# Will this change to a Trainium2 kernel pass its check?

The kernel runs 3 model parts in a row (fastc, vitl, phimoe) on the 8 cores of one Trainium2 chip. It is written with Tile and Bass and kept as a source tree under src/, which a build step joins into one file. The check builds it, runs it in the instruction-level simulator with the race detector on, and compares the outputs with a reference. The source before the change passes.

## The change

~~~diff
--- a/src/vitl/attn.py
+++ b/src/vitl/attn.py
@@ -1,6 +1,8 @@
 from src.common.attend import Shape, attend
 from src.common.base import BF, F32, P, Alu
-from src.common.exchange import scatter
+from src.common.exchange import Opened, scatter
+from src.common.rank0 import ARMS, route
+from src.common.base import CORES, POOL
 from src.common.project import down
 from src.vitl import config as C
 from src.vitl.plan import ATTN_OUT as OUT
@@ -17,9 +19,21 @@
         value=lambda h, i: v[:, i, 1 + 65 * h : 66 + 65 * h], row=None,
         values=lambda out: out[:, 1:129].rearrange("p (h e) -> p h e", h=2), sums=lambda out: out[:, 0:130:129], tiles=[q, k, v, mixed, env.bv], first=[],
     )
+    mine = keep.tile("v_mine", [P, 8, P], BF)
+    probe = keep.tile("v_probe", [1, 8, 16], BF)
+    opened = Opened(kit, [mine[:], probe[:]], 8)
     attend(kit, shape, zone, lambda j: [(mixed[:, j, :], slice(0, P))], env.bv[:])
-    mine = keep.tile("v_mine", [P, 8, P], BF)
-    scatter(kit, [(mine[:], "p R c", mixed[:], "p S c")])
+    scatter(kit, [(mine[:], "p R c", mixed[:], "p S c")], opened=opened)
+    cc = opened.cc
+    for arm in kit.tc.SwitchCoreId([POOL], n=ARMS):
+        rank = arm.logical % CORES
+        if rank:
+            way = route(arm.logical)
+            cc.remote_dma(probe[:, rank, :], mixed[0:1, 7, 0:16], remote_sem=cc.sems[rank], pid=way.peer_pid, routing_id=way.peer_routing_id, dma_engine_mask=way.peer_dma_mask)
+        else:
+            for r in (1, 2, 3, 4, 5, 6, 7):
+                cc.wait_inc(cc.sems[r], route(arm.logical + r).peer_dma_mask.bit_count(), acquire=[probe[:, r, :]], block_collective=True)
+    opened.close()
     meanwhile()
     env.stream.arrival(mine, mine[0:1, 0, 0:1])
     env.stream.cap = "vpast"
~~~

## Review

The diff replaces a plain scatter with an explicit Opened, and adds a probe DMA from each of ranks 1 to 7 and seven waits on rank 0, in src/vitl/attn.py. Where are Opened, scatter and opened defined and used across src/, and which other kernels pass an opened value?

~~~text
$ grep -rnE 'Opened|opened' src
src/vitl/layer.py:45:        self.opened = meet(self.kit, [self.full[:, :, C.PIECES[piece]]], stream=f"y1{piece}")
src/vitl/layer.py:53:        collect(kit, [(lambda r: full[:, r, cols], full[:, :, cols], y1[:, cols])], then=store, engines=(POOL, SP), opened=self.opened)
src/vitl/qkv.py:2:from src.common.exchange import Opened, scatter
src/vitl/qkv.py:25:    opened = Opened(kit, [env.q[:], env.k[:], recv], 3)
src/vitl/qkv.py:41:        scatter(kit, [((env.q if n == "q" else env.k)[:], "p R c", sends[n][:], "p S c")], opened=opened)
src/vitl/qkv.py:51:    scatter(kit, [(recv, "p R c", send[:], "p S c")], opened=opened)
src/common/rank0.py:4:from src.common.exchange import Opened
src/common/rank0.py:9:    return Opened(kit, wholes, sets, alternate_barrier_sems=True, stream=stream)
src/common/rank0.py:10:def collect(kit, *sets, then=None, engines=(POOL,), stream=None, opened=None):
src/common/rank0.py:11:    opened = opened or meet(kit, [whole for moves in sets for _, whole, _ in moves], len(sets), stream)
src/common/rank0.py:12:    cc = opened.cc
src/common/rank0.py:29:    opened.close()
src/common/rank0.py:30:def share(kit, source, whole, part, opened):
src/common/rank0.py:31:    cc, (sem,) = opened.cc, opened.cc.sems
src/common/rank0.py:43:    opened.close()
src/common/exchange.py:3:class Opened:
src/common/exchange.py:12:def scatter(kit, *sets, opened=None):
src/common/exchange.py:13:    _run(kit, sets, "rearrange", opened)
src/common/exchange.py:14:def gather(kit, *sets, opened=None):
src/common/exchange.py:15:    _run(kit, sets, "repeat", opened)
src/common/exchange.py:16:def _run(kit, sets, form, opened):
src/common/exchange.py:17:    opened = opened or Opened(kit, [move[0] for moves in sets for move in moves], len(sets))
src/common/exchange.py:18:    cc = opened.cc
src/common/exchange.py:20:        sem, total = opened.next(), 0
src/common/exchange.py:25:    if not opened.left:
src/common/exchange.py:26:        opened.close()
src/phimoe/last.py:2:from src.common.exchange import Opened, scatter
src/phimoe/last.py:12:        self.opened = meet(kit, [self.normed[:]])
src/phimoe/last.py:17:        share(kit, 7, self.normed[:], mine[:], self.opened)
src/phimoe/last.py:22:        self.opened = Opened(kit, [self.parts[:]])
src/phimoe/last.py:51:        scatter(kit, [(self.parts[:], "p R c", part[:].rearrange("p a s k c -> p (a s) (k c)"), "p S c")], opened=self.opened)
src/fastc/layer.py:69:    opened = meet_mixed(kit, env, arena.right.restart())
src/fastc/layer.py:82:    x = attention(kit, env, x, arena.left.restart(), arena.right, before, meanwhile, opened)
src/fastc/attn.py:4:from src.common.exchange import Opened, scatter
src/fastc/attn.py:15:    opened = Opened(kit, [env.window[:], env.rest[:]], 2)
src/fastc/attn.py:18:    return opened
src/fastc/attn.py:19:def attention(kit, env, tiles, zone, keep, before, meanwhile, opened):
src/fastc/attn.py:45:    scatter(kit, [move(window[:], mb, EDGE, P)], opened=opened)
src/fastc/attn.py:47:    scatter(kit, [move(rest[:, :, 4:44], ma, 0, 32), move(rest[:, :, 0:4], mb, EDGE + P, P), move(rest[:, :, 44:], mb, 0, P)], opened=opened)
src/fastc/qkv.py:2:from src.common.exchange import Opened, scatter
(44 lines in all)
~~~

Opened and _run are in src/common/exchange.py lines 3 to 26; src/common/rank0.py also builds one with alternate_barrier_sems. How does Opened count semaphores, what does next() hand out, and which wait does _run issue on it?

~~~text
$ cat -n src/common/exchange.py | sed -n '1,50p'
1	from src.common.base import CORES
2	GROUP = [list(range(CORES))]
3	class Opened:
4	    def __init__(self, kit, buffers, sets=1, **options):
5	        self.context = kit.tc.collective(replica_groups=GROUP, sems=sets, shared_outs=buffers, **options)
6	        self.cc, self.left = self.context.__enter__(), sets
7	    def next(self):
8	        self.left -= 1
9	        return self.cc.sems[len(self.cc.sems) - self.left - 1]
10	    def close(self):
11	        self.context.__exit__(None, None, None)
12	def scatter(kit, *sets, opened=None):
13	    _run(kit, sets, "rearrange", opened)
14	def gather(kit, *sets, opened=None):
15	    _run(kit, sets, "repeat", opened)
16	def _run(kit, sets, form, opened):
17	    opened = opened or Opened(kit, [move[0] for moves in sets for move in moves], len(sets))
18	    cc = opened.cc
19	    for moves in sets:
20	        sem, total = opened.next(), 0
21	        for dst, dst_dims, src, src_dims, *sizes in moves:
22	            sizes = {"R": CORES, "S": CORES} | (sizes[0] if sizes else {})
23	            total += cc.remote_dma_broadcast_einops(dst, src, remote_sem=sem, sizes=sizes, **{form: f"R {src_dims} -> S {dst_dims}"})
24	        cc.wait_inc(sem, total, acquire=[move[0] for move in moves])
25	    if not opened.left:
26	        opened.close()
~~~

The grep showed that src/common/rank0.py lines 10 to 43 hold collect and share, and the diff imports ARMS and route from that file. How do these send to a peer, which engine arms are used, and how is the wait count written?

~~~text
$ cat -n src/common/rank0.py | sed -n '1,50p'
1	from concourse.libnrt import ArmIdentity
2	from concourse.replica_groups import get_cc_xor_peer_info
3	from src.common.base import CORES, POOL
4	from src.common.exchange import Opened
5	ARMS = 128
6	def route(logical, to=0):
7	    return get_cc_xor_peer_info(logical, logical % CORES ^ to)
8	def meet(kit, wholes, sets=1, stream=None):
9	    return Opened(kit, wholes, sets, alternate_barrier_sems=True, stream=stream)
10	def collect(kit, *sets, then=None, engines=(POOL,), stream=None, opened=None):
11	    opened = opened or meet(kit, [whole for moves in sets for _, whole, _ in moves], len(sets), stream)
12	    cc = opened.cc
13	    for arm in kit.tc.SwitchCoreId(list(engines), n=ARMS):
14	        rank = arm.logical % CORES
15	        if not rank:
16	            cc.wait_entry_barrier(synchronizes=[])
17	        for sem, moves in zip(cc.sems, sets):
18	            if rank:
19	                way = route(arm.logical)
20	                for place, _, part in moves:
21	                    cc.remote_dma(place(rank), part, remote_sem=sem, pid=way.peer_pid, routing_id=way.peer_routing_id, dma_engine_mask=way.peer_dma_mask)
22	            else:
23	                chip = [ArmIdentity(k, n=ARMS).logical for k in range(ARMS)]
24	                mates = [core for core in chip if core // CORES == arm.logical // CORES and core % CORES]
25	                count = len(moves) * sum(route(core).peer_dma_mask.bit_count() for core in mates)
26	                cc.wait_inc(sem, count, acquire=[whole for _, whole, _ in moves])
27	        if then and not rank:
28	            then()
29	    opened.close()
30	def share(kit, source, whole, part, opened):
31	    cc, (sem,) = opened.cc, opened.cc.sems
32	    for arm in kit.tc.SwitchCoreId([POOL], n=ARMS):
33	        rank = arm.logical % CORES
34	        if rank == source:
35	            for to in range(CORES):
36	                if to != source:
37	                    way = route(arm.logical, to)
38	                    cc.remote_dma(whole, part, remote_sem=sem, pid=way.peer_pid, routing_id=way.peer_routing_id, dma_engine_mask=way.peer_dma_mask)
39	            kit.nc.gpsimd.tensor_copy(whole, part)
40	        else:
41	            cc.wait_entry_barrier(synchronizes=[])
42	            cc.wait_inc(sem, route(arm.logical - rank + source, rank).peer_dma_mask.bit_count(), acquire=[whole])
43	    opened.close()
~~~

The diff changes src/vitl/attn.py around its lines 17 to 30, and the grep showed no Opened there before. Where do keep, mixed and zone come from, and what follows the scatter?

~~~text
$ cat -n src/vitl/attn.py | sed -n '1,60p'
1	from src.common.attend import Shape, attend
2	from src.common.base import BF, F32, P, Alu
3	from src.common.exchange import scatter
4	from src.common.project import down
5	from src.vitl import config as C
6	from src.vitl.plan import ATTN_OUT as OUT
7	ORDER = [("fill", 0), ("neg", 0), ("pv", 0), ("fill", 1), ("put", 0), ("back", 0), ("put", 1)]
8	def attention(kit, env, y0, zone, keep, meanwhile):
9	    nc, q, k, v = kit.nc, env.q, env.k, env.v
10	    part = lambda h: slice(C.E * h, C.E * h + C.E)
11	    mixed = keep.tile("v_mixed", [P, 8, P], BF)
12	    halves = lambda lo, hi: [[(0, lo, hi), (1, lo, hi)]]
13	    shape = Shape(
14	        name="va", heads=[0, C.E], q_tiles=8, k_tiles=8, scale=0.125, order=ORDER, early=[], warm=0,
15	        fills=halves(0, 512) + halves(512, 1024), stacks=[[(0, range(4)), (1, range(4))], [(0, range(4, 8)), (1, range(4, 8))]],
16	        q=lambda h, j: q[part(h), j, :], raw=lambda h, j: q[part(h), j, :], keys=lambda h, lo, hi: k[part(h)].rearrange("p r c -> p (r c)")[:, lo:hi], k=lambda h, i: k[part(h), i, :],
17	        value=lambda h, i: v[:, i, 1 + 65 * h : 66 + 65 * h], row=None,
18	        values=lambda out: out[:, 1:129].rearrange("p (h e) -> p h e", h=2), sums=lambda out: out[:, 0:130:129], tiles=[q, k, v, mixed, env.bv], first=[],
19	    )
20	    attend(kit, shape, zone, lambda j: [(mixed[:, j, :], slice(0, P))], env.bv[:])
21	    mine = keep.tile("v_mine", [P, 8, P], BF)
22	    scatter(kit, [(mine[:], "p R c", mixed[:], "p S c")])
23	    meanwhile()
24	    env.stream.arrival(mine, mine[0:1, 0, 0:1])
25	    env.stream.cap = "vpast"
26	    env.stream.refill()
27	    x = keep.tile("v_x1", [P, C.D], F32)
28	    for s in range(2):
29	        w = env.stream.get(f"vo{s}")[:].rearrange("p (k n) -> p k n", k=8)
30	        y = kit.arena.bank(f"vo_y{s}", [P, 512], F32, OUT[s])
31	        down(kit, [([y[:]], None)], lambda c, _: mine[:, c, :], lambda c: w[:, c, :], 8, env.row_o[:, s * 512 : (s + 1) * 512])
32	        nc.vector.tensor_tensor(out=x[:, s * 512 : (s + 1) * 512], in0=y[:], in1=y0[:], op=Alu.add)
33	    env.stream.done("vo0", "vo1")
34	    env.stream.refill()
35	    return x
~~~

The lines read show next() gives sems[0] to scatter and leaves sems[1] to sems[7] for the seven senders, and Opened passes sems=8 to tc.collective. Where does lib define collective, wait_inc, block_collective and the entry barrier?

~~~text
$ grep -rnE 'def collective|def wait_inc|block_collective|def wait_entry_barrier|alternate_barrier_sems|class .*Collective|def remote_dma' lib/concourse
(library or docs, not printed)
~~~

In src/vitl/attn.py keep supplies mixed and now mine and probe ahead of attend; those lines do not show where keep lies. Which arenas does the layer hand to attention, and what does meanwhile do after the scatter? The path comes from the grep line src/vitl/layer.py:45.

~~~text
$ cat -n src/vitl/layer.py | sed -n '1,75p'
1	from src.common.base import BF, POOL, SP, P, Act, Env
2	from src.common.consts import fill_bias, first_rows, load_column, load_row, zero_rows
3	from src.common.rank0 import collect, meet
4	from src.common.warm import load_table, spread_row
5	from src.vitl import config as C
6	from src.vitl.attn import attention
7	from src.vitl.mlp import mlp, start
8	from src.vitl.qkv import qkv
9	from src.vitl.weights import columns
10	def settle(kit, const):
11	    env = Env()
12	    first_rows(kit)
13	    env.row_o = zero_rows(kit, const, "v_row_o", C.D)
14	    return env
15	def prepare(kit, env, stream, const, temp):
16	    nc, ins = kit.nc, kit.ins
17	    env.stream = stream
18	    env.cols = columns(kit).load(const, temp, 7, nc.gpsimd)
19	    fill_bias(env.row_o, ins["vitl_b_o"], nc.gpsimd)
20	    env.row_down = load_row(kit, const, "v_row_down", ins["vitl_b_down"], nc.gpsimd)
21	    env.bv = load_column(kit, const, "v_bv", ins["vitl_b_v"], nc.gpsimd)
22	def run(kit, env, y0, rest, publish, meanwhile, beside, keys):
23	    arena = kit.arena
24	    keep = arena.right.restart()
25	    qkv(kit, env, y0, arena.left.restart(), keep, rest)
26	    env.stream.arrival(env.v, env.v[0:1, 0, 2:3])
27	    env.stream.extra(keys, arena.keep.part(0, 8 * 1024))
28	    env.stream.refill(upto="vl4")
29	    publish()
30	    def at_exchange():
31	        load_table(kit, Act.Silu)
32	        env.b_down = arena.rows.tile("v_b_down", [P, C.D], BF, at=8704)
33	        spread_row(kit, env.b_down[:], env.row_down, 6, "b_down")
34	        meanwhile()
35	    x = attention(kit, env, y0, arena.left.restart(), keep, at_exchange)
36	    send, steps = beside(x)
37	    start(kit, env, x, arena.left.restart(), send)
38	    env.stream.cap = "vu6"
39	    full = arena.ring.tile("y1_full", [P, 8, C.D], BF, at=8 * 1024)
40	    mlp(kit, env, arena.left, arena.keep, steps, Publisher(kit, full))
41	class Publisher:
42	    def __init__(self, kit, full):
43	        self.kit, self.full = kit, full
44	    def meet(self, piece):
45	        self.opened = meet(self.kit, [self.full[:, :, C.PIECES[piece]]], stream=f"y1{piece}")
46	    def store(self, y1, piece):
47	        cols = C.PIECES[piece]
48	        self.kit.nc.sync.dma_start(out=self.kit.outs[1][0:P, cols], in_=y1[:, cols])
49	    def send(self, y1, piece):
50	        kit, nc, full, cols = self.kit, self.kit.nc, self.full, C.PIECES[piece]
51	        rows = kit.outs[1][:, :].rearrange("(r p) c -> p r c", p=P)
52	        store = lambda: nc.sync.dma_start(out=rows[:, 1:8, cols], in_=full[:, 1:8, cols])
53	        collect(kit, [(lambda r: full[:, r, cols], full[:, :, cols], y1[:, cols])], then=store, engines=(POOL, SP), opened=self.opened)
~~~

The grep points to lib/concourse/tile.py line 603 for TileCollectiveContext and line 727 for wait_inc, and the layer passes arena.right as keep and arena.left as zone. What does a blocking wait do, and how are a slot's semaphores cleared and protected from a later collective's sends?

~~~text
$ cat -n lib/concourse/tile.py | sed -n '603,682p'
(library or docs, not printed)
~~~

The class text begins at lib/concourse/tile.py line 603, and the grep put wait_inc at lines 727 to 806 of that file. Which later or earlier instructions does the wait hold, and what does block_collective=True change about the semaphore and its clear?

~~~text
$ cat -n lib/concourse/tile.py | sed -n '727,806p'
(library or docs, not printed)
~~~

The text of wait_inc says that a dependent placed after the join of a branch waits for the largest count announced by any arm, and its code calls _refuse_a_slot_in_two_hands; the lines read do not give the ring size. Where are the ring slots and _refuse_a_slot_in_two_hands in tile.py?

~~~text
$ grep -rnE '_refuse_a_slot_in_two_hands|two_hands|collective_sem_ring|num_collective_sem|NUM_COLLECTIVE|collective_sems|collective_ring|ring slots?|slots of the ring' lib/concourse/tile.py
(library or docs, not printed)
~~~

The first grep listed src/phimoe/last.py lines 12 and 22 as keeping an Opened in self.opened for use at lines 17 and 51, which may stay open across the changed code. When is that meet made, and how far from its share?

~~~text
$ cat -n src/phimoe/last.py | sed -n '1,54p'
1	from src.common.base import BF, F32, P, Act, Alu
2	from src.common.exchange import Opened, scatter
3	from src.common.rank0 import meet, share
4	from src.phimoe import config as C
5	from src.vitl.config import SLOPE
6	from src.phimoe.plan import LAST_UP as UP, LAST_DOWN as DOWN, LAST_TOTAL as TOTAL
7	KC = 8
8	class Last:
9	    def __init__(self, kit, env, vit, big, small):
10	        self.kit, self.env, self.vit, self.big, self.small = kit, env, vit, big, small
11	        self.normed = big.tile("l_normed", [P, KC, C.B], BF, at=0)
12	        self.opened = meet(kit, [self.normed[:]])
13	    def send(self, h):
14	        kit, nc = self.kit, self.kit.nc
15	        mine = self.small.tile("l_mine", [P, KC, C.B], BF)
16	        nc.vector.tensor_copy(mine[:], h[:, :, P - C.B :])
17	        share(kit, 7, self.normed[:], mine[:], self.opened)
18	        self.env.stream.arrival(self.normed, self.normed[0:1, 0, 0:1])
19	    def keep(self, x):
20	        kit, nc = self.kit, self.kit.nc
21	        self.parts = self.big.tile("l_parts", [P, 8, KC * C.MINE], BF, at=4096)
22	        self.opened = Opened(kit, [self.parts[:]])
23	        self.x = self.small.tile("l_x", [P, KC * P], BF)
24	        nc.vector.tensor_scalar(out=self.x[:], in0=x[:], scalar1=SLOPE, scalar2=None, op0=Alu.mult)
25	    def up(self):
26	        kit, nc = self.kit, self.kit.nc
27	        w = self.env.stream.get("vu0")[:].rearrange("p (k n) -> p k n", k=8)
28	        pre = kit.arena.bank("l_pre", [P, 4, C.B], F32, UP)
29	        for m in range(4):
30	            for c in range(KC):
31	                nc.tensor.matmul(pre[:, m, :], lhsT=w[:, c, m * P : (m + 1) * P], rhs=self.normed[:, c, :], start=c == 0, stop=c == KC - 1)
32	        self.hid = self.small.tile("l_hid", [P, 4, C.B], BF)
33	        self.env.stream.done("vu0")
34	        for m in range(4):
35	            nc.scalar.activation(out=self.hid[:, m, :], in_=pre[:, m, :], func=Act.Silu, scale=SLOPE, bias=self.vit.bias[:, m : m + 1])
36	    def down(self):
37	        kit, nc, env = self.kit, self.kit.nc, self.env
38	        halves = [env.stream.get(key)[:].rearrange("p (k n) -> p k n", k=8) for key in ("vl0", "vr0")]
39	        out = kit.arena.bank("l_down", [P, KC, C.B], F32, DOWN)
40	        for c in range(KC):
41	            cols = slice(c * P, (c + 1) * P)
42	            nc.tensor.matmul(out[:, c, :], lhsT=self.x[:, cols], rhs=env.only7[:], start=True, stop=False)
43	            for k in range(4):
44	                w = halves[c // 4][:, k, c % 4 * P : (c % 4 + 1) * P]
45	                nc.tensor.matmul(out[:, c, :], lhsT=w, rhs=self.hid[:, k, :], start=False, stop=k == 3)
46	        part = self.small.tile("l_part", [P, 4, 2, KC, C.MINE], BF)
47	        halves = out[:].rearrange("p k (s c) -> p s k c", s=2)
48	        nc.vector.tensor_scalar(out=part[:, 0, :, :, :], in0=halves, scalar1=1.0 / SLOPE, scalar2=None, op0=Alu.mult)
49	        flat = part[:].rearrange("p a s k c -> p a (s k c)")
50	        nc.vector.tensor_copy(flat[:, 1:4, :], flat[:, 0:1, :].to_broadcast([P, 3, 2 * KC * C.MINE]))
51	        scatter(kit, [(self.parts[:], "p R c", part[:].rearrange("p a s k c -> p (a s) (k c)"), "p S c")], opened=self.opened)
52	        env.stream.arrival(self.parts, self.parts[0:1, 0, 0:1])
53	        env.stream.cap = None
54	    def total(self):
~~~

The lines read show Last.__init__ opening a one-slot meet at src/phimoe/last.py line 12, closed by share at line 17; they do not show when these run. Where do Last and send stand in src/phimoe/layer.py?

~~~text
$ cat -n src/phimoe/layer.py | sed -n '20,80p'
20	    nc, ident = kit.nc, kit.ident
21	    env.stream = stream
22	    env.cols = columns(kit).load(const, temp, 6, nc.gpsimd)
23	    env.mean, env.ones32 = const.tile("p_mean", [P, P], BF), const.tile("p_ones16", [C.MINE, P], F32)
24	    nc.gpsimd.memset(env.mean[:], 1.0 / 1024)
25	    nc.gpsimd.memset(env.ones32[:], 1.0)
26	    env.ident32 = const.tile("p_ident16", [C.MINE, C.MINE], F32)
27	    nc.gpsimd.tensor_copy(env.ident32[:], ident[0 : C.MINE, 0 : C.MINE])
28	    flags, flag = temp.tile("p_flags", [P, 2, 8], F32), const.tile("p_flag", [P, 2], F32)
29	    nc.gpsimd.memset(flags[:], 0.0)
30	    nc.gpsimd.memset(flags[:, 0, 7:8], 1.0)
31	    nc.gpsimd.memset(flags[:, 1, 0:2], 1.0)
32	    nc.gpsimd.tensor_copy(flag[:], flags[:, :, bass.ds(kit.pid, 1)])
33	    env.only7, env.first2 = const.tile("p_only7", [P, C.B], BF), const.tile("p_first2", [P, P], BF)
34	    nc.gpsimd.tensor_scalar(out=env.only7[:], in0=ident[:, P - C.B :], scalar1=flag[:, 0:1], scalar2=None, op0=Alu.mult)
35	    nc.gpsimd.tensor_scalar(out=env.first2[:], in0=ident[:], scalar1=flag[:, 1:2], scalar2=None, op0=Alu.mult)
36	def turn_keys(kit, env):
37	    nc = kit.nc
38	    env.keys = kit.arena.rows.restart().tile("p_keys", [P, C.MINE, C.S + 1], BF)
39	    past = env.stream.get("kpast")[:].rearrange("p (n e) -> p n e", e=P)
40	    for i in range(C.MINE // 2):
41	        out = kit.arena.bank(f"kt{i}", [P, 2, C.S], F32, (2, 3, 4, 5, 0, 1)[i % 6])
42	        for k in range(2):
43	            for s in range(2):
44	                nc.tensor.matmul(out[:, k, s * P : (s + 1) * P], lhsT=past[:, 4 * i + 2 * k + s, :], rhs=kit.ident[:], start=True, stop=True)
45	        nc.vector.tensor_copy(env.keys[:, 2 * i : 2 * i + 2, 0 : C.S], out[:])
46	    env.stream.done("kpast")
47	def beside_mlp(kit, env, vit, x):
48	    arena = kit.arena
49	    low, big, small = arena.right.part(0, 10 * 1024), arena.right.part(14400, 8 * 1024), arena.keep.part(0, 12 * 1024)
50	    late = arena.right.part(10 * 1024, 4 * 1024)
51	    keys, env.y1 = env.keys, low.tile("l_y1", [P, 8, C.MINE], BF)
52	    last, norm, qkv = Last(kit, env, vit, big, small), Norm(kit, env, small), Qkv(kit, env, small)
53	    attn, end = Attention(kit, env, late, small), Finish(kit, env, big, small)
54	    return last.send, {
55	        0: [lambda: last.keep(vit.xb)],
56	        2: [attn.clear],
57	        5: [last.up],
58	        7: [last.down],
59	        13: [last.total],
60	        14: [norm.center],
61	        15: [norm.scale],
62	        16: [end.clear],
63	        17: [norm.apply],
64	        18: [lambda: qkv.project(norm.h, range(0, 3))],
65	        19: [lambda: qkv.project(norm.h, range(3, 5)), lambda: qkv.value(norm.h)],
66	        20: [lambda: qkv.rotate(keys, attn.diagonal())],
67	        21: [lambda: attn.scores(keys)],
68	        24: [attn.turn],
69	        25: [lambda: attn.mix(qkv.v)],
70	        28: [lambda: end.product(attn.mixed, range(0, 8))],
71	        29: [lambda: end.product(attn.mixed, range(8, 16)), end.send],
72	        64: [end.total],
73	    }
~~~

The grep in tile.py gave line 2137 for the two-hands refusal and lines 2038, 2042 and 2111 on the ring, but not the code around them. What condition raises the refusal, and how does the ring hand out slots?

~~~text
$ cat -n lib/concourse/tile.py | sed -n '2095,2174p'
(library or docs, not printed)
~~~

The lines of tile.py read last show that a wait on a slot handed out by the ring is refused when a later taker, not on another path, has already been awaited, or when an earlier such holder waited on the slot after this one took it; src/phimoe/layer.py shows that beside_mlp places big at arena.right offset 14400. The ring size, Arena's tile release, the sizes in qkv and the reads of x in start were not read and stay open. Does the 256-byte probe push v_x1 into l_normed, and how does that end?

## Verdict

1. The change puts v_mine and a new v_probe (8 * 16 * 2 = 256 bytes) in keep, which is arena.right restarted (src/vitl/layer.py:24, 35), ahead of attend, and takes eight slots.
2. Counts: next() gives sems[0] to scatter (exchange.py:7-9). Each rank r from 1 to 7 sends once on sems[r], and rank 0 waits for that route's engine count; different slots do not mix. The arms may announce different counts on one slot: what depends on it inside an arm awaits that arm's count, and what depends on it past the join awaits the highest of the arms' counts (tile.py:756-760). These lines close the count hazard.
3. Barrier: all cores send in scatter before the arms, and rank 0 waits after its own send, so no send of that set stands behind a blocking wait. The new sends read mixed, which is written by then.
4. Slots: no wait of an older holder was seen in between; the ring size is unread, so this is open.
5. Memory weighs most. v_x1 (attn.py:27) follows v_probe, so it moves up 256 bytes. beside_mlp places big at right offset 14400 with l_normed at its start (phimoe/layer.py:49, last.py:11), likely just where v_x1 ended before. v_x1 likely now reaches into l_normed.
6. layer.py:36 runs beside(x), which makes l_normed and its ready signal, before start reads x at line 37. The slot of l_normed then waits for the release of v_x1, whose readers come later, likely behind the exchange that needs that signal. Arena's release rule and start are unread, so a bad read or data race remains possible; deadlock is judged likeliest.

Forecast: deadlock.

## The check

~~~text
tile_stack_fastc_vitl_phimoe.py: 41 modules, 1733 lines
E   concourse.bass_interp.DeadlockException: Deadlock detected!
E   Tile w34_4272 (needed by I-5989, InstRemoteWaitInc from src/common/stream.py:30) is waiting for a slot of tag 'offset=72704 bytes=8192 bufs=1 align_bytes=32' of pool 'sbuf' (bufs=1); all of that tag's slots are held by w20_1850.
E   Tile w35_4350 (needed by I-5995, InstRemoteWaitInc from src/common/stream.py:30) is waiting for a slot of tag 'offset=80896 bytes=8192 bufs=1 align_bytes=32' of pool 'sbuf' (bufs=1); all of that tag's slots are held by w21_1855.
E   Tile w36_4382 (needed by I-6000, InstRemoteWaitInc from src/common/stream.py:30) is waiting for a slot of tag 'offset=89088 bytes=8192 bufs=1 align_bytes=32' of pool 'sbuf' (bufs=1); all of that tag's slots are held by w22_2119.
E   Tile w37_4387 (needed by I-6005, InstRemoteWaitInc from src/common/stream.py:30) is waiting for a slot of tag 'offset=97280 bytes=8192 bufs=1 align_bytes=32' of pool 'sbuf' (bufs=1); all of that tag's slots are held by w23_2125.
E   Tile w38_4415 (needed by I-6010, InstRemoteWaitInc from src/common/stream.py:30) is waiting for a slot of tag 'offset=105472 bytes=8192 bufs=1 align_bytes=32' of pool 'sbuf' (bufs=1); all of that tag's slots are held by w24_2131.
E   Tile w39_4502 (needed by I-6015, InstRemoteWaitInc from src/common/stream.py:30) is waiting for a slot of tag 'offset=113664 bytes=8192 bufs=1 align_bytes=32' of pool 'sbuf' (bufs=1); all of that tag's slots are held by w25_2136.
E   Tile w40_4541 (needed by I-6020, InstRemoteWaitInc from src/common/stream.py:30) is waiting for a slot of tag 'offset=121856 bytes=8192 bufs=1 align_bytes=32' of pool 'sbuf' (bufs=1); all of that tag's slots are held by w26_2410.
E   Tile w41_4671 (needed by I-6025, InstRemoteWaitInc from src/common/stream.py:30) is waiting for a slot of tag 'offset=130048 bytes=8192 bufs=1 align_bytes=32' of pool 'sbuf' (bufs=1); all of that tag's slots are held by w27_2416.
E   Tile l_normed_3742 (needed by I-3743, InstRemoteDMABroadcastHostgenTriggerAnt from src/common/exchange.py:6) is waiting for a slot of tag 'offset=186432 bytes=512 bufs=1 align_bytes=32' of pool 'sbuf' (bufs=1); live tiles on the bytes of that tag's free slots: v_x1_3707.
E   If the tiles on a line above must be live at the same time, raise bufs= for their tag or give some of them another tag.
E   If tiles on the same bytes must be live at the same time, give one of them other bytes, for example with offset= or a larger ring window.
Core 0 deadlocked waiting for tile slot w34_4272 (space=SB, bytes=1048576, tag=Some("offset=72704 bytes=8192 bufs=1 align_bytes=32_sbuf_95")) in I-5989
Core 0 deadlocked waiting for tile slot w35_4350 (space=SB, bytes=1048576, tag=Some("offset=80896 bytes=8192 bufs=1 align_bytes=32_sbuf_95")) in I-5995
Core 0 deadlocked waiting for tile slot w36_4382 (space=SB, bytes=1048576, tag=Some("offset=89088 bytes=8192 bufs=1 align_bytes=32_sbuf_95")) in I-6000
Core 0 deadlocked waiting for tile slot w37_4387 (space=SB, bytes=1048576, tag=Some("offset=97280 bytes=8192 bufs=1 align_bytes=32_sbuf_95")) in I-6005
Core 0 deadlocked waiting for tile slot w38_4415 (space=SB, bytes=1048576, tag=Some("offset=105472 bytes=8192 bufs=1 align_bytes=32_sbuf_95")) in I-6010
Core 0 deadlocked waiting for tile slot w39_4502 (space=SB, bytes=1048576, tag=Some("offset=113664 bytes=8192 bufs=1 align_bytes=32_sbuf_95")) in I-6015
Core 0 deadlocked waiting for tile slot w40_4541 (space=SB, bytes=1048576, tag=Some("offset=121856 bytes=8192 bufs=1 align_bytes=32_sbuf_95")) in I-6020
Core 0 deadlocked waiting for tile slot w41_4671 (space=SB, bytes=1048576, tag=Some("offset=130048 bytes=8192 bufs=1 align_bytes=32_sbuf_95")) in I-6025
Core 0 deadlocked waiting for tile slot l_normed_3742 (space=SB, bytes=65536, tag=Some("offset=186432 bytes=512 bufs=1 align_bytes=32_sbuf_95")) in I-3743
(cores stuck: [0]; every core's waits and its program are in check.log)
1 failed
~~~

## Finding the cause

The check answers the last question: l_normed waits for bytes held by v_x1, and the scheduler reports a deadlock. Where is the arena with its tile, part and restart methods?

~~~text
$ grep -rnE 'class Arena|class Zone|def restart|def part|def tile|right ?=|\.right\b|at=' src
src/main.py:15:def tile_stack_fastc_vitl_phimoe_kernel(tc, ins, outs):
src/vitl/layer.py:24:    keep = arena.right.restart()
src/vitl/layer.py:32:        env.b_down = arena.rows.tile("v_b_down", [P, C.D], BF, at=8704)
src/vitl/layer.py:39:    full = arena.ring.tile("y1_full", [P, 8, C.D], BF, at=8 * 1024)
src/vitl/mlp.py:19:    y1 = keep.tile("y1", [P, C.D], BF, at=12 * 1024)
src/schedule.py:23:        env = fastc.begin(kit, stream, arena.const, arena.right)
src/schedule.py:27:            others.extend((vitl.settle(kit, arena.const), phimoe.settle(kit, arena.const, arena.right)))
src/schedule.py:29:            vitl.prepare(kit, others[0], stream, arena.const, arena.right)
src/schedule.py:30:            phimoe.prepare(kit, others[1], stream, arena.const, arena.right)
src/common/arena.py:6:class Zone:
src/common/arena.py:9:    def tile(self, name, shape, dtype, at=None):
src/common/arena.py:19:    def restart(self, at=0):
src/common/arena.py:22:    def part(self, start, size):
src/common/arena.py:25:class Arena:
src/common/stream.py:53:    return zone.tile(f"w{name}", [P, SLOT], BF, at=at)
src/phimoe/layer.py:49:    low, big, small = arena.right.part(0, 10 * 1024), arena.right.part(14400, 8 * 1024), arena.keep.part(0, 12 * 1024)
src/phimoe/layer.py:50:    late = arena.right.part(10 * 1024, 4 * 1024)
src/phimoe/last.py:11:        self.normed = big.tile("l_normed", [P, KC, C.B], BF, at=0)
src/phimoe/last.py:21:        self.parts = self.big.tile("l_parts", [P, 8, KC * C.MINE], BF, at=4096)
src/phimoe/finish.py:10:        self.every = self.big.tile("p_every_o", [P, 8, C.KC * N], BF, at=4096)
src/phimoe/finish.py:36:        y2 = self.big.tile("p_y2", [C.B, C.D], BF, at=0)
src/fastc/layer.py:61:    hooks = (lambda: (env.first.turn(), prepare_qkv(kit, env, arena.const, arena.right)),)
src/fastc/layer.py:63:    behind = lambda: settle(kit, env, arena.const, arena.keep, arena.right)
src/fastc/layer.py:69:    opened = meet_mixed(kit, env, arena.right.restart())
src/fastc/layer.py:71:    env.diag = Diagonals(kit, arena.right, env.cols)
src/fastc/layer.py:82:    x = attention(kit, env, x, arena.left.restart(), arena.right, before, meanwhile, opened)
src/fastc/layer.py:84:    x = ffn(kit, env, "f2", x, C.OWNED, C.OWN, OWN_PARTS, arena.right.restart(), arena.keep)
~~~

The output places v_x1 on the bytes of l_normed, and v_x1 comes from keep, which qkv fills first at src/vitl/layer.py line 25. Which tiles does src/vitl take from keep, in what order and with which sizes, and where is x read after beside(x)?

~~~text
$ grep -rnE 'keep\.tile|\.tile\(|def start|\bx\[|send\(' src/vitl
src/vitl/layer.py:32:        env.b_down = arena.rows.tile("v_b_down", [P, C.D], BF, at=8704)
src/vitl/layer.py:39:    full = arena.ring.tile("y1_full", [P, 8, C.D], BF, at=8 * 1024)
src/vitl/layer.py:49:    def send(self, y1, piece):
src/vitl/mlp.py:8:def start(kit, env, x, zone, send):
src/vitl/mlp.py:10:    env.h = normed(kit, zone, NORM, [lambda: x[:]], [[(ALL, ALL, ALL)]], P, C.KC, lambda c: cols("g_m", c), lambda c: cols("b_m", c), C.EPS, "vm", idle=((12, 7),))
src/vitl/mlp.py:11:    env.bias = zone.tile("vm_bias", [P, 32], F32)
src/vitl/mlp.py:14:    send(env.h)
src/vitl/mlp.py:15:    env.xb = zone.tile("vm_xb", [P, C.D], F32)
src/vitl/mlp.py:16:    nc.vector.tensor_tensor(out=env.xb[:], in0=x[:], in1=env.b_down[:], op=Alu.add)
src/vitl/mlp.py:19:    y1 = keep.tile("y1", [P, C.D], BF, at=12 * 1024)
src/vitl/mlp.py:20:    hid = zone.tile("vm_hid", [P, 32, P], BF)
src/vitl/mlp.py:56:        publisher.send(y1, 0)
src/vitl/mlp.py:62:        publisher.send(y1, 1)
src/vitl/mlp.py:69:        publisher.send(y1, 2)
src/vitl/attn.py:13:    mixed = keep.tile("v_mixed", [P, 8, P], BF)
src/vitl/attn.py:22:    mine = keep.tile("v_mine", [P, 8, P], BF)
src/vitl/attn.py:23:    probe = keep.tile("v_probe", [1, 8, 16], BF)
src/vitl/attn.py:41:    x = keep.tile("v_x1", [P, C.D], F32)
src/vitl/attn.py:46:        nc.vector.tensor_tensor(out=x[:, s * 512 : (s + 1) * 512], in0=y[:], in1=y0[:], op=Alu.add)
src/vitl/qkv.py:10:    z = zone.tile("v_z", [P, 512], BF)
src/vitl/qkv.py:16:    h = zone.tile("v_h", [P, C.KC, P], BF)
src/vitl/qkv.py:22:    env.q, env.k, env.v = keep.tile("vq", [P, 8, P], BF), keep.tile("vk", [P, 8, P], BF), keep.tile("vv", [P, 8, SLOT], BF)
src/vitl/qkv.py:29:        sends[n] = zone.tile("s_" + n, [P, 8, P], BF)
src/vitl/qkv.py:43:    send = zone.tile("s_v", [P, 8, P], BF)
~~~

These lines answer that x is read at src/vitl/mlp.py line 16, after send at line 14, and that keep holds vq, vk, vv, v_mixed, v_mine, v_probe, v_x1 in order. How does Zone in src/common/arena.py treat at=, alignment and the cursor, and how large are the zones?

~~~text
$ cat -n src/common/arena.py | sed -n '1,60p'
1	KB = 1024
2	SLOTS, SLOT_BYTES = 14, 8 * KB
3	PLAN = (("const", 12 * KB), ("rows", 11 * KB), ("ring", SLOTS * SLOT_BYTES), ("keep", 14 * KB), ("left", 19 * KB), ("right", 23 * KB))
4	BANK = 2 * KB
5	SIZE = {"dt.bfloat16": 2, "dt.float32": 4}
6	class Zone:
7	    def __init__(self, pool, name, start, size):
8	        self.pool, self.name, self.start, self.size, self.used, self.most = pool, name, start, size, 0, 0
9	    def tile(self, name, shape, dtype, at=None):
10	        width = SIZE[str(dtype)]
11	        for n in shape[1:]:
12	            width *= n
13	        at = self.used if at is None else at
14	        end = at + (width + 31) // 32 * 32
15	        assert end <= self.size, f"zone {self.name}: {name} ends at {end} of {self.size}"
16	        self.used = max(self.used, end)
17	        self.most = max(self.most, self.used)
18	        return self.pool.tile(list(shape), dtype, name=name, offset=self.start + at)
19	    def restart(self, at=0):
20	        self.used = at
21	        return self
22	    def part(self, start, size):
23	        assert start + size <= self.size
24	        return Zone(self.pool, f"{self.name}+{start}", self.start + start, size)
25	class Arena:
26	    def __init__(self, sbuf, psum):
27	        self.psum, self.zones, at = psum, {}, 0
28	        for name, size in PLAN:
29	            self.zones[name] = Zone(sbuf, name, at, size)
30	            at += size
31	    def __getattr__(self, name):
32	        return self.zones[name]
33	    def bank(self, name, shape, dtype, bank):
34	        return self.psum.tile(list(shape), dtype, name=name, offset=bank * BANK)
35	    def banks(self, name, shape, dtype, numbers):
36	        return [self.bank(f"{name}{i}", shape, dtype, n) for i, n in enumerate(numbers)]
~~~

The same grep names SLOT in the shape of vv at src/vitl/qkv.py line 22 without its value. What is SLOT there, and does qkv read or write more of keep before attention begins?

~~~text
$ cat -n src/vitl/qkv.py | sed -n '1,55p'
1	from src.common.base import BF, F32, P, Act, Alu
2	from src.common.exchange import Opened, scatter
3	from src.common.norm import affine, normalize
4	from src.common.warm import warm
5	from src.vitl import config as C
6	from src.vitl.plan import QKV_NORM as NORM, QKV_QK as QK, QKV_V as V
7	SLOT = 2 * C.E + 4
8	def hidden(kit, env, y0, zone):
9	    nc, cols = kit.nc, env.cols
10	    z = zone.tile("v_z", [P, 512], BF)
11	    diag = normalize(kit, zone, y0[:], z[:], C.EPS, "vn")
12	    warm(kit, 12, 5, "vn")
13	    turned = kit.arena.bank("v_zt", [P, C.HALF, P], F32, NORM)
14	    for c in range(C.HALF):
15	        nc.tensor.matmul(turned[:, c, :], lhsT=z[:, c * P : (c + 1) * P], rhs=diag[:], start=True, stop=True)
16	    h = zone.tile("v_h", [P, C.KC, P], BF)
17	    for c in range(C.KC):
18	        affine(kit, nc.scalar if c < C.HALF else nc.vector, h[:, c, :], turned[:, c % C.HALF, :], cols("g_a", c), cols("b_a", c))
19	    return h
20	def qkv(kit, env, y0, zone, keep, between):
21	    nc, cols, stream, arena = kit.nc, env.cols, env.stream, kit.arena
22	    env.q, env.k, env.v = keep.tile("vq", [P, 8, P], BF), keep.tile("vk", [P, 8, P], BF), keep.tile("vv", [P, 8, SLOT], BF)
23	    nc.gpsimd.memset(env.v[:], 1.0)
24	    recv = env.v[:, :, 2 : 2 + 2 * C.E]
25	    opened = Opened(kit, [env.q[:], env.k[:], recv], 3)
26	    h = hidden(kit, env, y0, zone)
27	    sends, i = {}, 0
28	    for n in "qk":
29	        sends[n] = zone.tile("s_" + n, [P, 8, P], BF)
30	        for m in range(8):
31	            w = stream.get(f"v{n}{m // 4}")[:].rearrange("p (k n) -> p k n", k=8)
32	            out = arena.bank(f"{n}ps{m}", [P, P], F32, QK[i % 4])
33	            i += 1
34	            for c in range(C.KC):
35	                nc.tensor.matmul(out[:], lhsT=w[:, c, (m % 4) * P : (m % 4 + 1) * P], rhs=h[:, c, :], start=c == 0, stop=c == C.KC - 1)
36	            if m % 2:
37	                nc.vector.tensor_scalar(out=sends[n][:, m, :], in0=out[:], scalar1=cols("b_" + n, m), scalar2=None, op0=Alu.add)
38	            else:
39	                nc.scalar.activation(out=sends[n][:, m, :], in_=out[:], func=Act.Identity, bias=cols("b_" + n, m))
40	        stream.done(f"v{n}0", f"v{n}1")
41	        scatter(kit, [((env.q if n == "q" else env.k)[:], "p R c", sends[n][:], "p S c")], opened=opened)
42	    between()
43	    send = zone.tile("s_v", [P, 8, P], BF)
44	    for s in range(2):
45	        w = stream.get(f"vv{s}")[:].rearrange("p (k n) -> p k n", k=8)
46	        out = arena.bank(f"vps{s}", [P, 512], F32, V[s])
47	        for c in range(C.KC):
48	            nc.tensor.matmul(out[:], lhsT=h[:, c, :], rhs=w[:, c, :], start=c == 0, stop=c == C.KC - 1)
49	        nc.scalar.copy(out=send[:, 4 * s : 4 * s + 4, :], in_=out[:].rearrange("p (a b) -> p a b", b=P))
50	    stream.done("vv0", "vv1")
51	    scatter(kit, [(recv, "p R c", send[:], "p S c")], opened=opened)
~~~

The lines read give a Zone.tile that rounds each width up to 32 bytes and a right zone of 23 * 1024 = 23552 bytes, and qkv takes no other keep tile. Bytes 14400 + 8192 = 22592 and up lie past big. Which fastc tiles made before vitl could still live there?

~~~text
$ grep -rnE '\.tile\(|\.right|restart\(|ffn\(' src/fastc
src/fastc/layer.py:53:    env.half_bias = kit.arena.const.tile("half_bias", [P, C.KC], F32)
src/fastc/layer.py:61:    hooks = (lambda: (env.first.turn(), prepare_qkv(kit, env, arena.const, arena.right)),)
src/fastc/layer.py:63:    behind = lambda: settle(kit, env, arena.const, arena.keep, arena.right)
src/fastc/layer.py:64:    x, double = ffn(kit, env, "f1", env.x, C.WINDOW, C.WIN, PARTS, arena.left, arena.keep, hooks, between, behind, early=5)
src/fastc/layer.py:65:    qkv(kit, env, x, double, arena.left.restart())
src/fastc/layer.py:69:    opened = meet_mixed(kit, env, arena.right.restart())
src/fastc/layer.py:71:    env.diag = Diagonals(kit, arena.right, env.cols)
src/fastc/layer.py:80:            setattr(env, n, arena.rows.tile("f" + n, [P, C.D], BF))
src/fastc/layer.py:82:    x = attention(kit, env, x, arena.left.restart(), arena.right, before, meanwhile, opened)
src/fastc/layer.py:83:    x = conv(kit, env, x, arena.left.restart(), arena.keep.restart())
src/fastc/layer.py:84:    x = ffn(kit, env, "f2", x, C.OWNED, C.OWN, OWN_PARTS, arena.right.restart(), arena.keep)
src/fastc/layer.py:86:    y0 = final(kit, env, 0, x[0](), arena.left.restart(), arena.keep)
src/fastc/final.py:12:    z = zone.tile(f"fin_z{t}", [n, C.D], F32)
src/fastc/final.py:15:    y = (keep if t else kit.arena.keep.part(13 * 1024, 1024)).tile(f"y0_{t}", [n, C.D], BF)
src/fastc/attn.py:13:    env.mixed_a, env.mixed_b = keep.tile("mixed_a", [C.E, 256 + 2 * EDGE], BF), keep.tile("mixed_b", [C.E, 1024 + 2 * EDGE], BF)
src/fastc/attn.py:14:    env.window, env.rest = keep.tile("window", [P, 4, P], BF), keep.tile("window_a", [P, 4, C.N1], BF)
src/fastc/attn.py:61:        new = keep.tile(f"fo_x{t}", y.shape, F32)
src/fastc/conv.py:10:    u = zone.tile("u", [P, C.KC, C.WIN], BF)
src/fastc/conv.py:23:            th[m] = zone.tile(f"th{m}", [P, P], F32)
src/fastc/conv.py:37:        t = zone.tile("th_rest", [P, C.KC, n], F32)
src/fastc/conv.py:64:        new = keep.tile(f"pw2_x{t}", y.shape, F32)
src/fastc/ffn.py:8:def ffn(kit, env, name, tiles, picks, width, parts, zone, keep, hooks=(), between=None, behind=None, early=0):
src/fastc/ffn.py:10:    hid, rest = zone.tile(name + "_hid", [128, 16, width], BF), width - 128
src/fastc/ffn.py:28:            summed = zone.tile(f"{name}_sum{i}", [128, 8, rest], F32)
src/fastc/ffn.py:60:        new = keep.tile(f"{name}_x{t}", outs[t][0].shape, F32)
src/fastc/ffn.py:68:        new = keep.tile(f"{name}_x{t}", outs[t][0].shape, F32)
src/fastc/load.py:6:    x0, x1 = zone.tile("x0", [P, C.D], BF), zone.tile("x1", [C.N1, C.D], BF)
src/fastc/load.py:22:                t = temp.tile(f"{name}_{part}", [n, 32], BF)
src/fastc/load.py:24:                self.raw[name, part], self.four[name, part] = t, temp.tile(f"{name}4_{part}", [n, 4, 32], BF)
src/fastc/load.py:25:            setattr(self, name, zone.tile(name, [P, C.OWN], BF))
src/fastc/load.py:40:    mask, mine = zone.tile("mask", [P, 64], BF), zone.tile("mask8", [P, 8], BF)
src/fastc/load.py:48:        self.kit, self.cols, self.tile = kit, cols, zone.tile("diag", [P, C.TAPS * C.KC, P], BF)
src/fastc/qkv.py:9:    env.w_qk = zone.tile("w_qk", [P, C.KC, C.HEADS, 2, C.E], BF)
src/fastc/qkv.py:17:    x, sin = zone.tile("qk_x", [P, C.HEADS, C.OWN], BF), zone.tile("qk_sin", [P, C.HEADS, C.OWN], BF)
src/fastc/qkv.py:18:    cos = zone.tile("qk_cos", [P, C.HEADS, C.OWN], BF)
src/fastc/qkv.py:51:    env.qkb, env.qka = keep.tile("fqkb", [P, 2, 8, P], BF), keep.tile("fqka", [P, 2, 8, 32], BF)
src/fastc/qkv.py:52:    env.ka, env.v = keep.tile("fka", [P, 2, 8, 16], BF), keep.tile("fv", [P, 10, C.E + 1], BF)
src/fastc/qkv.py:64:    qk, vb, va = zone.tile("s_qk", [P, C.HEADS, C.OWN], BF), zone.tile("s_vb", [P, C.HEADS, C.E], BF), zone.tile("s_va", [32, C.HEADS, C.E], BF)
~~~

The earlier grep named src/schedule.py lines 23 to 30 as handing arena.right to fastc, vitl and phimoe preparation. In what order do these run before the vitl layer, and does any of them hold right while attention runs?

~~~text
$ cat -n src/schedule.py | sed -n '1,65p'
1	from src.common.arena import Arena
2	from src.common.base import ACT, DVE, PE, POOL, Kit
3	from src.common.consts import constants
4	from src.common.stream import Stream
5	from src.fastc import layer as fastc
6	from src.fastc.weights import loads as fastc_loads
7	from src.phimoe import layer as phimoe
8	from src.phimoe.weights import loads as phimoe_loads
9	from src.vitl import layer as vitl
10	from src.vitl.weights import loads as vitl_loads
11	TAIL = "vu0 vu1 vl0 vr0 vu2 vu3 vl2 pq0 pq1 pkv vu4 vl4 vu5 vpast vu6 po0 vu7 vl6 po1 vr2 vr4 vr6"
12	def all_loads(kit):
13	    head, loads = vitl_loads(kit)
14	    loads |= phimoe_loads(kit)
15	    return fastc_loads(kit.ins) + head + [loads[key] for key in TAIL.split()], loads["kpast"]
16	def run(tc, ins, outs):
17	    with tc.sbuf_pool(name="sbuf", bufs=1) as sbuf, tc.psum_pool(name="psum", bufs=1) as psum, tc.manual_schedule(engines={PE, POOL, DVE, ACT}):
18	        arena = Arena(sbuf, psum)
19	        kit = Kit(tc, ins, outs, arena)
20	        loads, keys = all_loads(kit)
21	        stream = Stream(kit, loads)
22	        constants(kit)
23	        env = fastc.begin(kit, stream, arena.const, arena.right)
24	        stream.refill(upto="pw1")
25	        others = []
26	        def settle():
27	            others.extend((vitl.settle(kit, arena.const), phimoe.settle(kit, arena.const, arena.right)))
28	        def prepare():
29	            vitl.prepare(kit, others[0], stream, arena.const, arena.right)
30	            phimoe.prepare(kit, others[1], stream, arena.const, arena.right)
31	        def turn():
32	            others[0].cols.turn()
33	            others[1].cols.turn()
34	        y0, rest, publish = fastc.run(kit, env, settle, prepare, turn)
35	        vit, phi = others
36	        vitl.run(kit, vit, y0, rest, publish, lambda: phimoe.turn_keys(kit, phi), lambda x: phimoe.beside_mlp(kit, phi, vit, x), keys)
~~~

The lines answer that fastc ffn and the preparation use right before vitl.run, and src/vitl/layer.py line 24 restarts it; the last ffn takes f2_hid there, and its f2_sum tiles come from the same zone (src/fastc/ffn.py:10, 28), all likely dead. Does a probe at right offset 22592, outside keep's cursor, free l_normed's bytes, and does anything else then stop the check?

The scheduler names l_normed, 512 bytes at 186432, waiting on live v_x1. keep is the right zone, which starts at 12 + 11 + 112 + 14 + 19 = 168 KB = 172032, so 186432 is right offset 14400. vq, vk, v_mixed and v_mine take 2048 bytes each, and vv takes 8 * (2 * 64 + 4) * 2 = 2112, so v_x1 of 4096 used to fill 10304 to 14400 exactly. The new v_probe of 256 bytes, made before it, moves v_x1 to 10560 to 14656, under l_normed. The stuck I-3743 comes from src/common/exchange.py line 6, the opening that Last makes at last.py line 12 when beside(x) runs, before start reads x at src/vitl/mlp.py lines 10 and 16. The slot waits for the release of v_x1, and its later reads likely wait behind that opening in the engines' manual order: a cycle. The other stuck w tiles likely only follow.

~~~diff
--- a/src/vitl/attn.py
+++ b/src/vitl/attn.py
@@ -20,7 +20,7 @@
         values=lambda out: out[:, 1:129].rearrange("p (h e) -> p h e", h=2), sums=lambda out: out[:, 0:130:129], tiles=[q, k, v, mixed, env.bv], first=[],
     )
     mine = keep.tile("v_mine", [P, 8, P], BF)
-    probe = keep.tile("v_probe", [1, 8, 16], BF)
+    probe = kit.arena.right.part(22592, 256).tile("v_probe", [1, 8, 16], BF)
     opened = Opened(kit, [mine[:], probe[:]], 8)
     attend(kit, shape, zone, lambda j: [(mixed[:, j, :], slice(0, P))], env.bv[:])
     scatter(kit, [(mine[:], "p R c", mixed[:], "p S c")], opened=opened)
~~~

The build should get past l_normed, since v_x1 again ends at right offset 14400 and the probe occupies 22592 to 22848, past big and inside the zone's 23552. The check likely passes; the point-to-point probe sends are the part not yet run.

~~~text
tile_stack_fastc_vitl_phimoe.py: 41 modules, 1733 lines
Relative error of output 0 in the simulator: 4.304e-03
Relative error of output 1 in the simulator: 5.078e-03
Relative error of output 2 in the simulator: 6.583e-03
1 passed
~~~

## Why

In src/vitl/attn.py the change took v_probe, 256 bytes, from keep ahead of v_x1, which moved v_x1 from right offsets 10304 to 14400 up to 10560 to 14656. The tile l_normed starts at right offset 14400 and is opened at src/phimoe/last.py:12 inside beside(x), before start reads x at src/vitl/mlp.py:16. The build reported that opening (I-3743, src/common/exchange.py:6) waiting for the slot of l_normed, with v_x1 live on its bytes. With only the probe moved, to right offset 22592, the check passed, which bears out the placement; the runs do not isolate which order kept v_x1 live. In these runs v_x1 ending at 14400, where l_normed begins, held before the change and in the version that passed, while v_x1 reaching past it deadlocked the build.

Read before the verdict: src/common/exchange.py:1-50, src/common/rank0.py:1-50, src/vitl/attn.py:1-60, src/vitl/layer.py:1-75, lib/concourse/tile.py:603-682, lib/concourse/tile.py:727-806, src/phimoe/last.py:1-54, src/phimoe/layer.py:20-80, lib/concourse/tile.py:2095-2174.
